# Will this change to a Trainium2 kernel pass its check?

The kernel runs 3 model parts in a row (internvit, dcn, santa) on the 8 cores of one Trainium2 chip. It is written with Tile and Bass and kept as a source tree under src/, which a build step joins into one file. The check builds it, runs it in the instruction-level simulator with the race detector on, and compares the outputs with a reference. The source before the change passes.

## The change

~~~diff
--- a/src/dcn/cross0.py
+++ b/src/dcn/cross0.py
@@ -1,7 +1,7 @@
 import concourse.bass as bass
 from src.dcn import config as cfg
 from src.dcn import weights
-from src.common.pe import accumulate
+from src.common.pe import accumulate, warm
 from src.common.types import ACT, ALU, BF16, P
 def product(k, f, bank, w, rhs, n):
     for m in range(2):
@@ -56,6 +56,7 @@
     pp = k.arena.pp
     with k.flows.section("dcn_first") as f:
         const = weights.columns(k, f, d, pp[0][:, 0, :].bitcast(BF16))
+        f.finish(f.pe.tick(warm(k, pp[1][:, 0, :], 36)), k.c.ones, pp[1])
         a = First(k, f, d, d.parts[0])
         a.cross(const)
         a.deep(const)
--- a/src/dcn/cross1.py
+++ b/src/dcn/cross1.py
@@ -2,7 +2,7 @@
 from src.dcn.cross0 import product, share
 from src.dcn.rows import turn_own
 from src.internvit.feed import down
-from src.internvit.mlp import share as vit_share
+from src.internvit.mlp import share_b
 from src.common.norm import statistics
 from src.common.pe import accumulate, turn
 from src.common.types import ACT, ALU, LOG_EXP, P
@@ -52,21 +52,21 @@
         out, _ = share(k, f, d.parts[1])
         out, shared = share(k, f, d.parts[2], *out)
         done = down(k, f, m, pp[3], None, range(8))
-        turned = turn_own(k, f, m.y0A, m.y0rA, pp[0][:, 0, :], *out)
         f.finish(done, m.hid, pp[3], k.stream.slot("down0"), k.stream.slot("down1"))
-        for o in (*out[2:], turned):
+        for o in out[2:]:
             f.finish(o, pp[0], pp[1])
         f.finish(a.read, d.cols2)
         f.finish(a.summed, pp[2], d.cols2)
         f.finish(a.kept, pp[2])
         f.finish(a.rows, k.c.identf)
-        f.finish(shared, k.stream.slot("d23"))
+        f.finish(shared, k.stream.slot("d23"), k.c.ident)
 def last_product(k, m):
     pp = k.arena.pp
     with k.flows.section("vit_last") as f:
         done = down(k, f, m, pp[3], None, range(8, 16))
         f.finish(done, m.hid, k.stream.slot("down2"), k.stream.slot("down3"))
-        vit_share(k, f, m, "B", pp[3], done, None)
+        share_b(k, f, m, pp[3], done)
+        f.finish(turn_own(k, f, m.y0A, m.y0rA, pp[0][:, 0, :]), pp[0])
 class PartB:
     def __init__(self, k, f, d, banks):
         self.d, self.b = d, Second(k, f, d, d.parts[1], *banks)
--- a/src/dcn/finish.py
+++ b/src/dcn/finish.py
@@ -34,8 +34,8 @@
     with k.flows.section("dcn_tokens") as f:
         bank = [pp[0][:, i, 0:P].bitcast(BF16).rearrange("p (m q) -> p m q", m=2) for i in range(2)]
         ready = normalize(k, f, d, p)
-        for b in range(2):
-            m, z = deep(k, f, d, p, b, pp[2][:, b, :], ready)
+        made = [deep(k, f, d, p, b, pp[2][:, b, :], ready) for b in range(2)]
+        for b, (m, z) in enumerate(made):
             f.pe.wait(m)
             t = f.pe.tick(turn(k, [bank[b][:, i, 0:96] for i in range(2)], blocks(p.y1[0:96, b, :], 2)))
             f.dve.wait(m)
--- a/src/internvit/half_b.py
+++ b/src/internvit/half_b.py
@@ -18,16 +18,16 @@
     with k.flows.section("vit_half_b") as f:
         xt, xb = prepare(k, f, v, m, pp[3][:, 1, :].bitcast(BF16).rearrange("p (k q) -> p k q", k=8))
         a = Half(k, f, v, m, "A", pp[0][:, 1, 0:128], f.dve)
-        bank = pp[0][:, 0, :].rearrange("p (k q) -> p k q", k=8)
+        banks = [pair[:, 0, 0:256].rearrange("p (k q) -> p k q", k=4) for pair in (pp[0], pp[3])]
         f.dve.wait(xb)
-        between = {2: [lambda: a.project(bank, range(0, 4))], 4: [lambda: a.project(bank, range(4, 8)), a.residual], 7: [a.mean]}
-        att.stage(f, 3, False, v.mixb, between)
+        half = lambda i: [lambda: a.project(banks[i], range(4 * i, 4 * i + 4)), lambda: a.residual(range(4 * i, 4 * i + 4))]
+        att.stage(f, 3, False, v.mixb, {2: half(0), 4: half(1), 7: [a.mean]})
         k.stream.issue(f, "d23", xt)
         a.center()
         att.invert(f, 3, 0)
         a.variance(lambda: att.invert(f, 3, 1))
         att.divide(f, 3, v.mixb)
-        f.pe.tick(warm(k, pp[3][:, 0, :], 60))
+        f.pe.tick(warm(k, pp[3][:, 0, :], 96))
         a.finish()
         a.carry()
         f.finish(att.mixfree[1], v.mixb, v.rc, pp[1])
--- a/src/internvit/mlp.py
+++ b/src/internvit/mlp.py
@@ -2,7 +2,7 @@
 from src.internvit import config as cfg
 from src.internvit.feed import Up, down
 from src.internvit.norm2 import Half
-from src.common.types import ALU, GELU, LOG_EXP, wide
+from src.common.types import ACT, ALU, GELU, LOG_EXP, wide
 def first(k, v, m, fold):
     nc, pp = k.nc, k.arena.pp
     k.pid = nc.vector.partition_id()
@@ -14,7 +14,7 @@
             up.part(g)
             up.gelu(g)
             if g == 0:
-                k.stream.issue(f, "sd0", up.done[0])
+                k.stream.issue(f, "su2", up.done[0])
             if g == 1:
                 o = b.project(pp[3][:, 0, :].rearrange("p (k q) -> p k q", k=8))
                 f.finish(o, v.gotB, k.stream.slot("wo0"), k.stream.slot("wo1"))
@@ -35,7 +35,7 @@
         f.finish(b.carried, m.rsB, m.cB, m.x2B, v.xb, m.db)
         f.finish(up.out[3], pp[0], pp[1])
         done = down(k, f, m, pp[2], up.out)
-        share(k, f, m, "A", pp[2], done, b.carried)
+        share_a(k, f, m, pp[2], done, b.carried)
         f.finish(done, m.hid, *(k.stream.slot(f"down{j}") for j in range(4)))
 def second_up(k, m, beside):
     pp = k.arena.pp
@@ -50,17 +50,33 @@
 def used_up(k, flag):
     with k.flows.section("vit_used_up") as f:
         f.finish(f.pool.tick(k.nc.gpsimd.memset(flag[:], 1.0)), flag)
-def share(k, f, m, h, pair, done, carried):
+def share_a(k, f, m, pair, done, carried):
     nc = k.nc
     out = pair[:].rearrange("p b (m q) -> p (b m) q", m=4)
     ls = wide(k.late.block(cfg.N + "ls_m", cfg.KB), cfg.OWN)
-    c, x2, s = (getattr(m, n + h) for n in ("c", "x2", "s"))
+    c, x2, s = m.cA, m.x2A, m.sA
     f.dve.wait(done, carried)
     f.finish(f.dve.tick(nc.vector.tensor_mul(s[:], out[:, :, 64:128], ls)), s)
     t = f.dve.tick(nc.vector.tensor_mul(c[:], out[:, :, 0:64], ls))
     f.dve.wait(t)
     o = f.dve.tick(nc.vector.tensor_add(c[:], c[:], x2[:]))
     f.finish(o, c, x2, pair, k.late.cols)
+def share_b(k, f, m, pair, done):
+    nc, dve, act = k.nc, [], []
+    for bank in (0, 1):
+        mine, his = slice(4 * bank, 4 * bank + 4), range(4 - 4 * bank, 8 - 4 * bank)
+        out = [pair[:, i, :].rearrange("p (m q) -> p m q", m=4) for i in (bank, 1 - bank)]
+        f.dve.wait(done, *act)
+        ls = wide(k.late.block(cfg.N + "ls_m", cfg.KB)[:, mine], cfg.OWN)
+        dve.append(f.dve.tick(nc.vector.tensor_mul(m.cB[:, mine, :], out[0][:, :, 0:64], ls)))
+        f.act.wait(done, *dve[:bank])
+        for i, j in enumerate(his):
+            ins = nc.scalar.activation(m.sB[:, j, :], out[1][:, i, 64:128], ACT.Identity, scale=k.late.col(cfg.N + "ls_m", j))
+        act.append(f.act.tick(ins))
+    f.finish(dve[1], m.cB, pair, k.late.cols)
+    f.finish(act[1], m.sB, pair, k.late.cols)
+def residual_b(k, f, m):
+    f.finish(f.dve.tick(k.nc.vector.tensor_add(m.cB[:], m.cB[:], m.x2B[:])), m.cB, m.x2B)
 def total_a(k, m):
     with k.flows.section("vit_total_A") as f:
         for p, q in PARTS.items():
--- a/src/internvit/norm2.py
+++ b/src/internvit/norm2.py
@@ -1,7 +1,7 @@
 from src.internvit import config as cfg
 from src.common.norm import center, column_sums, inverse_root
 from src.common.pe import accumulate
-from src.common.types import P, wide
+from src.common.types import ALU, P, wide
 class Half:
     def __init__(self, k, f, v, m, name, stats, helper):
         self.k, self.f, self.v, self.m, self.stats, self.helper = k, f, v, m, stats, helper
@@ -14,19 +14,20 @@
     def project(self, bank, blocks=range(cfg.KB)):
         f, k = self.f, self.k
         w = [k.stream.view("wo0"), k.stream.view("wo1")]
-        for m in blocks:
-            ins = accumulate(k, bank[:, m, :], ((w[j // 4][:, j % 4, m * P : (m + 1) * P], self.got[:, j, :]) for j in range(cfg.KB)))
+        for i, m in enumerate(blocks):
+            ins = accumulate(k, bank[:, i, :], ((w[j // 4][:, j % 4, m * P : (m + 1) * P], self.got[:, j, :]) for j in range(cfg.KB)))
         self.projected, self.bank = f.pe.tick(ins), bank
         return self.projected
-    def residual(self):
+    def residual(self, blocks=range(cfg.KB)):
         f, nc, v = self.f, self.k.nc, self.v
         f.dve.wait(self.projected)
-        m = f.dve.tick(nc.vector.tensor_mul(self.c[:], self.bank, self.wide("ls_a")))
-        f.dve.wait(m)
-        self.x2m = f.dve.tick(nc.vector.tensor_add(self.x2[:], self.c[:], v.xb[:, :, self.s]))
+        for i, m in enumerate(blocks):
+            ins = nc.vector.scalar_tensor_tensor(self.x2[:, m, :], self.bank[:, i, :], self.k.late.col(cfg.N + "ls_a", m), v.xb[:, m, self.s], ALU.mult, ALU.add)
+        self.x2m = f.dve.tick(ins)
         self.helper.wait(self.x2m)
         copy = nc.scalar.copy if self.helper is f.act else self.helper.eng.tensor_copy
-        self.xhm = self.helper.tick(copy(self.xh[:], self.x2[:]))
+        b = slice(blocks[0], blocks[-1] + 1)
+        self.xhm = self.helper.tick(copy(self.xh[:, b, :], self.x2[:, b, :]))
     def mean(self):
         self.summed = column_sums(self.k, self.f, self.stats[:, 0:64], self.xh, self.xhm)
     def center(self):
--- a/src/santa/mlp.py
+++ b/src/santa/mlp.py
@@ -1,6 +1,7 @@
 import concourse.bass as bass
 from src.dcn.cross1 import PartB
 from src.dcn.rows import turn_own
+from src.internvit.mlp import residual_b
 from src.santa.down import down
 from src.santa.up import Norm, spread, up
 def run_up(k, s, d, vm):
@@ -16,6 +17,7 @@
         between = {2: [lambda: marks.extend(part.rest())], 5: [own]}
         hid = up(k, f, s, norm, banks, between)
         f.sp.wait(norm.h[4])
+        residual_b(k, f, vm)
         f.dve.wait(*turned)
         for half, y0r in (("A", vm.y0rA), ("B", vm.y0rB)):
             m = f.dve.tick(nc.vector.tensor_copy(s.every0[half][:, 0], y0r[:]))
--- a/src/santa/up.py
+++ b/src/santa/up.py
@@ -39,6 +39,7 @@
             work()
     for j in range(12, 16):
         norm.block(j)
+    k.stream.ready(f.pe, "su3")
     out = []
     for bank in range(4):
         for m in (2 * bank, 2 * bank + 1):
~~~

## Review

The change renames the stream issue of sd0 to su2 and adds a ready call for su3. Which lines of src/ name the stream slots, issues, views and ready calls?

~~~text
$ grep -rnE 'stream\.|"s[ud][0-9]"|"wo[01]"|"d23"' src
src/internvit/norm2.py:16:        w = [k.stream.view("wo0"), k.stream.view("wo1")]
src/internvit/feed.py:11:        w = [k.stream.view(f"up{g // 2 * 2 + i}") for i in range(2)]
src/internvit/feed.py:26:        w = k.stream.view(f"down{j // 4}")
src/internvit/mlp.py:17:                k.stream.issue(f, "sd0", up.done[0])
src/internvit/mlp.py:20:                f.finish(o, v.gotB, k.stream.slot("wo0"), k.stream.slot("wo1"))
src/internvit/mlp.py:31:        f.finish(up.done[3], m.hA, *(k.stream.slot(f"up{j}") for j in range(4)))
src/internvit/mlp.py:39:        f.finish(done, m.hid, *(k.stream.slot(f"down{j}") for j in range(4)))
src/internvit/mlp.py:48:        f.finish(up.done[3], m.hB, *(k.stream.slot(f"up{j}") for j in range(4)))
src/internvit/half_b.py:25:        k.stream.issue(f, "d23", xt)
src/internvit/half_b.py:35:        f.finish(a.projected, k.stream.slot("wo0"), k.stream.slot("wo1"))
src/internvit/enter.py:10:        k.stream.issue(f, "d1")
src/dcn/config.py:7:    return out + [("d23", [(rows("w_d2"), (2, 1024)), (rows("w_d3"), (8, 256))])]
src/dcn/cross0.py:19:        m = product(k, f, self.z[0], k.stream.view("c0"), self.rhs, 8)
src/dcn/cross0.py:31:        m = product(k, f, self.z[1], k.stream.view("d1"), self.rhs, 8)
src/dcn/cross0.py:40:    nc, pp, w, out = k.nc, k.arena.pp, k.stream.view("d23", 0), []
src/dcn/cross0.py:68:        f.finish(z0, k.stream.slot("c0"))
src/dcn/cross0.py:69:        f.finish(z1, k.stream.slot("d1"))
src/dcn/cross0.py:74:        f.finish(shared, k.stream.slot("d23"), k.c.ident)
src/dcn/finish.py:14:    w3, out, r = k.stream.view("d23", 1), bank[0 : p.rows, 0:256], slice(0, p.rows)
src/dcn/finish.py:29:    f.finish(z, p.h2all, d.bn, d.bd3, k.c.ident, k.stream.slot("d23"))
src/dcn/finish.py:50:        f.finish(z, p.h2all, d.bn, d.bd3, k.stream.slot("d23"))
src/dcn/weights.py:6:        w = k.stream.view(key)
src/dcn/weights.py:7:        k.stream.ready(f.dve, key)
src/dcn/weights.py:9:        f.finish(m, k.stream.slot(key))
src/dcn/cross1.py:16:        z = product(k, f, self.z1, k.stream.view("c1"), lambda j: p.x1all[:, j // 2, j % 2, :], 16)
src/dcn/cross1.py:17:        f.finish(z, p.x1all, k.stream.slot("c1"))
src/dcn/cross1.py:56:        f.finish(done, m.hid, pp[3], k.stream.slot("down0"), k.stream.slot("down1"))
src/dcn/cross1.py:63:        f.finish(shared, k.stream.slot("d23"))
src/dcn/cross1.py:68:        f.finish(done, m.hid, k.stream.slot("down2"), k.stream.slot("down3"))
src/setup.py:17:    k.stream.plan(vit.loads(ins) + dcn.loads(ins) + santa.loads(ins), SLOTS)
src/santa/down.py:5:    w = [k.stream.view(f"sd{j}") for j in range(4)]
src/santa/mlp.py:11:        k.stream.issue(f, "sd3", rows)
src/santa/mlp.py:32:        f.end(s.h, k.c.identf, k.c.ident, *(k.stream.slot(f"su{j}") for j in range(4)), lanes=("pe",))
src/santa/mlp.py:40:        f.finish(z, s.hid, *(k.stream.slot(f"sd{j}") for j in range(4)))
src/santa/up.py:30:    w = [k.stream.view(f"su{j}") for j in range(4)]
~~~

The slots are planned in src/setup.py line 17, and stream.issue appears for sd0, d23, d1 and sd3. Where is the stream class?

~~~text
$ grep -rnE 'def (issue|ready|plan|slot|view|finish|end|tick|wait|section|warm|turn|turn_own|accumulate)\b|^class ' src
src/internvit/norm2.py:5:class Half:
src/internvit/norm2.py:42:    def finish(self):
src/internvit/feed.py:4:class Up:
src/internvit/attend.py:6:class Attend:
src/internvit/qkv.py:5:class Project:
src/internvit/ln1.py:80:class Turn:
src/dcn/parts.py:4:class Part:
src/dcn/rows.py:2:def turn_own(k, f, y, rows, bank, *free):
src/dcn/cross0.py:10:class First:
src/dcn/cross1.py:9:class Second:
src/dcn/cross1.py:33:    def turn(self, *free):
src/dcn/cross1.py:70:class PartB:
src/common/params.py:2:class Pack:
src/common/params.py:15:    def turn(self, f, loaded, psum):
src/common/arena.py:13:class Arena:
src/common/flow.py:4:class Lane:
src/common/flow.py:7:    def tick(self, ins):
src/common/flow.py:11:    def wait(self, *marks):
src/common/flow.py:16:class Flow:
src/common/flow.py:25:    def finish(self, mark, *tensors):
src/common/flow.py:27:    def end(self, *tensors, lanes=ENGINES):
src/common/flow.py:31:class Flows:
src/common/flow.py:38:    def section(self, name):
src/common/stream.py:1:class Stream:
src/common/stream.py:7:    def plan(self, loads, slots):
src/common/stream.py:11:    def slot(self, key):
src/common/stream.py:13:    def view(self, key, part=0):
src/common/stream.py:19:    def issue(self, flow, upto, credit=None):
src/common/stream.py:28:    def ready(self, lane, key):
src/common/exchange.py:5:class Line:
src/common/exchange.py:39:class Exchange:
src/common/pe.py:2:def accumulate(k, out, terms, **flags):
src/common/pe.py:7:def turn(k, out, src, exact=False):
src/common/pe.py:15:def warm(k, bank, n):
src/common/kernel.py:6:class Kernel:
src/santa/up.py:16:class Norm:
src/build.py:43:class Module:
~~~

The stream class is in src/common/stream.py. What do issue, ready and view wait for and record there?

~~~text
$ cat -n src/common/stream.py | sed -n '1,60p'
1	class Stream:
2	    def __init__(self, tc, arena):
3	        self.arena = arena
4	        self.sems = [tc.alloc_semaphore(f"slot_{i}") for i in range(len(arena.ring))]
5	        self.keys, self.loads, self.slots, self.marks = [], {}, {}, {}
6	        self.next = 0
7	    def plan(self, loads, slots):
8	        for (key, parts), slot in zip(loads, slots, strict=True):
9	            self.keys.append(key)
10	            self.loads[key], self.slots[key] = parts, slot
11	    def slot(self, key):
12	        return self.arena.ring[self.slots[key]]
13	    def view(self, key, part=0):
14	        at = 0
15	        for i, (_, (a, b)) in enumerate(self.loads[key]):
16	            if i == part:
17	                return self.slot(key)[:, at : at + a * b].rearrange("p (a b) -> p a b", a=a)
18	            at += a * b
19	    def issue(self, flow, upto, credit=None):
20	        flow.sp.wait(credit)
21	        last = self.keys.index(upto)
22	        while self.next <= last:
23	            key = self.keys[self.next]
24	            for part, (src, _) in enumerate(self.loads[key]):
25	                self.marks[key] = flow.load(flow.sp, self.sems[self.slots[key]], self.view(key, part), src)
26	            flow.finish(self.marks[key], self.slot(key))
27	            self.next += 1
28	    def ready(self, lane, key):
29	        lane.wait(self.marks[key])
~~~

The earlier list placed the plan call in src/setup.py line 17. What slots and tiles are set up there?

~~~text
$ cat -n src/setup.py | sed -n '1,60p'
1	from types import SimpleNamespace
2	from src.common import consts
3	from src.common.params import Pack
4	from src.dcn import config as dcn
5	from src.dcn import plan as dplan
6	from src.dcn.parts import PARTS, Part
7	from src.internvit import config as vit
8	from src.internvit import plan as vplan
9	from src.santa import config as santa
10	from src.santa import plan as splan
11	SLOTS = [*range(19), 0, 1, 9]
12	def setup(k):
13	    sem, ins = k.tc.alloc_semaphore, k.ins
14	    some = lambda name, n: [sem(f"{name}{i}") for i in range(n)]
15	    k.sems = SimpleNamespace(x=some("x", 4), own=some("own", 2), w=some("w", 3), early=sem("early"), late=sem("late"), tail=sem("tail"))
16	    consts.make(k)
17	    k.stream.plan(vit.loads(ins) + dcn.loads(ins) + santa.loads(ins), SLOTS)
18	    place, over = k.arena.place, k.arena.over_slots
19	    v, m, d, s = place("vit", vplan.ENTER), place("mlp", vplan.MLP), place("dcn", dplan.PLACES), place("santa", splan.PLACES)
20	    more = [(d, place("dcn2", dplan.LATER)), (d, over("dcn3", dplan.OVER_UP, 2, 4)), (d, over("dcn4", dplan.OVER_C0, 10))]
21	    more += [(s, place("santa2", splan.OVER_Y)), (s, over("santa3", splan.OVER_UP, 2, 4))]
22	    more += [(s, over(f"santa_{n}", places, n)) for n, places in splan.OVER_SLOTS.items()]
23	    for layer, tensors in more:
24	        vars(layer).update(vars(tensors))
25	    for n in ("y2a", "y2b", "every2a", "every2b"):
26	        setattr(s, n, [getattr(s, n + i) for i in "01"])
27	    d.parts = [Part(d, *p) for p in PARTS]
28	    s.every0, s.every1 = ({p: getattr(s, n + p) for p in parts} for n, parts in (("every0", "AB"), ("every1", "ABC")))
29	    v.xs = [getattr(v, f"xs{i}") for i in range(4)]
30	    k.late = Pack(k, vit.LATE, v.pk1, v.cols1, v.cols1b)
31	    k.tail = Pack(k, dcn.COLUMNS + santa.COLUMNS, d.pk2, d.cols2)
32	    return v, m, d, s
33	def arrivals(v, m, d, s):
34	    parts = [getattr(p, n) for n in ("yT", "x1all", "d2got", "stall", "h2all") for p in d.parts]
35	    return [v.srall, v.gotA, v.gotB, *(getattr(m, n + h) for n in "hg" for h in "AB"), d.flags, *parts, s.st3all, s.yall, *s.every0.values(), *s.every1.values(), s.got0, s.got1, *s.every2a, *s.every2b]
~~~

The kernel enters at src/main.py. What does it run there?

~~~text
$ cat -n src/main.py | sed -n '1,80p'
1	from concourse import mybir
2	from src import schedule
3	from src.common.kernel import Kernel
4	E = mybir.EngineType
5	ENGINES = (E.PE, E.Activation, E.DVE, E.Pool, E.SP)
6	ALL8 = ("core_a", "core_b", "hbm")
7	COLS = (None, ALL8)
8	VEC = (ALL8,)
9	def input_shard_spec():
10	    spec = {}
11	    for n in "qkv":
12	        spec["internvit_w_" + n] = COLS
13	        spec["internvit_b_" + n] = VEC
14	    for n in ("c0", "c1", "d1", "d2", "d3"):
15	        spec["dcn_w_" + n] = COLS
16	        spec["dcn_b_" + n] = VEC
17	    spec.update(internvit_w_up=(None, "hbm"), internvit_b_up=("hbm",), internvit_w_down=("hbm", None))
18	    spec.update(dcn_g_n=VEC, dcn_b_n=VEC, dcn_w_d2=(ALL8, None))
19	    spec.update(santa_w_up=COLS, santa_b_up=VEC, santa_w_down=(ALL8, None))
20	    return spec
21	def tile_stack_internvit_dcn_santa_kernel(tc, ins, outs):
22	    with Kernel(tc, ins, outs) as k, tc.manual_schedule(engines=set(ENGINES)):
23	        schedule.run(k)
~~~

src/main.py line 23 runs schedule.run. In what order do the changed sections run?

~~~text
$ cat -n src/schedule.py | sed -n '1,80p'
1	import concourse.bass as bass
2	from src.common.types import P
3	from src.dcn import cross0, cross1, finish, weights
4	from src.internvit import enter, half_b, ln1
5	from src.internvit import mlp as vmlp
6	from src.internvit.attend import Attend
7	from src.outputs import store
8	from src.santa import config as santa
9	from src.santa import mlp as smlp
10	from src.santa.down import reduce
11	from src.setup import arrivals, setup
12	def run(k):
13	    v, m, d, s = setup(k)
14	    pp, tiles = k.arena.pp, arrivals(v, m, d, s)
15	    att = Attend(k, v, (pp[0], pp[3]), [pp[2][:, i, :] for i in range(2)], [pp[1][:, i, :] for i in range(2)])
16	    ln1.padding(k, v)
17	    with k.x.line(len(tiles), [t[:] for t in tiles]) as line:
18	        internvit(k, line, v, m, d, s, att)
19	        dcn(k, line, m, d, s)
20	        tokens(k, line, m, d, s)
21	def internvit(k, line, v, m, d, s, att):
22	    ln1.statistics(k, v)
23	    line.gather(v.srall[0 : ln1.ROWS], v.sr[0 : ln1.ROWS], "R p c -> S p R c")
24	    enter.run(k, v, att)
25	    enter.to_owners(line, v.mixa, v.gotA)
26	    half_b.run(k, v, m, att)
27	    enter.to_owners(line, v.mixb, v.gotB)
28	    line.to_sibling(m.hA[:, 1], m.hA[:, 0])
29	    vmlp.first(k, v, m, lambda f: weights.fold(k, f))
30	    line.to_sibling(m.hB[:, 1], m.hB[:, 0])
31	    line.to_sibling(m.gA[:], m.sA[:])
32	    vmlp.second_up(k, m, lambda f: small_loads(k, f, d, s))
33	    vmlp.total_a(k, m)
34	    for p in d.parts:
35	        line.gather(p.yT, getattr(m, "y0A" + p.name), "R p j q -> S p R j q")
36	    vmlp.used_up(k, d.flag)
37	    line.meet(d.flags, d.flag)
38	def dcn(k, line, m, d, s):
39	    a, b, c = d.parts
40	    x1 = lambda p: line.gather(p.x1all, p.x1h, "R p m c -> S p R m c")
41	    d2 = lambda p: line.swap(p.d2got, p.d2p, "R p s c -> s p R c")
42	    st = lambda p: line.gather(p.stall[0 : p.rows], p.st[0 : p.rows], "R p b c -> S p R b c")
43	    h2 = lambda p: line.gather(p.h2all, p.h2, "R p c -> S p R c")
44	    cross0.run(k, d)
45	    for send in (x1, d2):
46	        send(a)
47	    for p in (b, c):
48	        x1(p)
49	    cross1.run_a(k, d, m)
50	    for send in (h2, st):
51	        send(a)
52	    for p in (b, c):
53	        d2(p)
54	    finish.run_a(k, d, s)
55	    line.gather(s.st3all[0 : a.rows], d.st3[0 : a.rows], "R p b c -> S p R b c")
56	    line.gather(s.yall, d.y1T, "R p m t -> S p R m t")
57	    cross1.last_product(k, m)
58	    line.to_sibling(m.gB[:], m.sB[:])
59	    line.to_first(rows(s, a), own_rows(s, m, "A"))
60	    vmlp.total_b(k, m)
61	def small_loads(k, f, d, s):
62	    b_down = k.ins[santa.N + "b_down"]
63	    own = [(s.bd[:, P * i : P * i + P], b_down[bass.ds(k.spid * P + 1024 * i, P)]) for i in range(2)]
64	    f.finish(weights.load_rows(k, f, d, *own), s.bd)
65	def rows(s, p):
66	    every = s.every1[p.name]
67	    return lambda r: every[0 : p.rows, r], p.y1[0 : p.rows], every
68	def own_rows(s, m, half):
69	    every = s.every0[half]
70	    return lambda r: every[:, r], getattr(m, "y0r" + half)[:], every
71	def tokens(k, line, m, d, s):
72	    a, b, c = d.parts
73	    smlp.run_up(k, s, d, m)
74	    line.to_first(own_rows(s, m, "B"))
75	    for what in ("1A", "0A", "0B"):
76	        store(k, s, what)
77	    line.gather(b.h2all, b.h2, "R p c -> S p R c")
78	    line.gather(b.stall[0 : b.rows], b.st[0 : b.rows], "R p b c -> S p R b c")
79	    cross1.run_c(k, d)
80	    line.gather(c.h2all, c.h2, "R p c -> S p R c")
~~~

The stream grep showed the issue of sd0 at src/internvit/mlp.py line 17. Which sections of this file read or write s, c and x2 of half B?

~~~text
$ cat -n src/internvit/mlp.py | sed -n '1,80p'
1	from src.dcn.parts import COLUMNS as PARTS
2	from src.internvit import config as cfg
3	from src.internvit.feed import Up, down
4	from src.internvit.norm2 import Half
5	from src.common.types import ALU, GELU, LOG_EXP, wide
6	def first(k, v, m, fold):
7	    nc, pp = k.nc, k.arena.pp
8	    k.pid = nc.vector.partition_id()
9	    with k.flows.section("vit_mlp_a") as f:
10	        nc.scalar.preload_act_table_set(GELU)
11	        b = Half(k, f, v, m, "B", pp[3][:, 1, 0:128], f.dve)
12	        up = Up(k, f, m, "A")
13	        for g in range(4):
14	            up.part(g)
15	            up.gelu(g)
16	            if g == 0:
17	                k.stream.issue(f, "sd0", up.done[0])
18	            if g == 1:
19	                o = b.project(pp[3][:, 0, :].rearrange("p (k q) -> p k q", k=8))
20	                f.finish(o, v.gotB, k.stream.slot("wo0"), k.stream.slot("wo1"))
21	                b.residual()
22	            if g == 2:
23	                b.mean()
24	                b.center()
25	        nc.scalar.preload_act_table_set(LOG_EXP)
26	        b.variance()
27	        b.finish()
28	        b.carry()
29	        fold(f)
30	        nc.scalar.preload_act_table_set(GELU)
31	        f.finish(up.done[3], m.hA, *(k.stream.slot(f"up{j}") for j in range(4)))
32	        f.finish(b.rsm, pp[3], k.c.eps6)
33	        f.finish(b.sqm, m.xhB)
34	        f.finish(b.varied, m.xhB, m.sqB, m.rsB, k.c.ones)
35	        f.finish(b.carried, m.rsB, m.cB, m.x2B, v.xb, m.db)
36	        f.finish(up.out[3], pp[0], pp[1])
37	        done = down(k, f, m, pp[2], up.out)
38	        share(k, f, m, "A", pp[2], done, b.carried)
39	        f.finish(done, m.hid, *(k.stream.slot(f"down{j}") for j in range(4)))
40	def second_up(k, m, beside):
41	    pp = k.arena.pp
42	    with k.flows.section("vit_up_b") as f:
43	        beside(f)
44	        up = Up(k, f, m, "B")
45	        for g in range(4):
46	            up.part(g)
47	            up.gelu(g)
48	        f.finish(up.done[3], m.hB, *(k.stream.slot(f"up{j}") for j in range(4)))
49	        f.finish(up.out[3], m.hid, k.late.cols, pp[0], pp[1])
50	def used_up(k, flag):
51	    with k.flows.section("vit_used_up") as f:
52	        f.finish(f.pool.tick(k.nc.gpsimd.memset(flag[:], 1.0)), flag)
53	def share(k, f, m, h, pair, done, carried):
54	    nc = k.nc
55	    out = pair[:].rearrange("p b (m q) -> p (b m) q", m=4)
56	    ls = wide(k.late.block(cfg.N + "ls_m", cfg.KB), cfg.OWN)
57	    c, x2, s = (getattr(m, n + h) for n in ("c", "x2", "s"))
58	    f.dve.wait(done, carried)
59	    f.finish(f.dve.tick(nc.vector.tensor_mul(s[:], out[:, :, 64:128], ls)), s)
60	    t = f.dve.tick(nc.vector.tensor_mul(c[:], out[:, :, 0:64], ls))
61	    f.dve.wait(t)
62	    o = f.dve.tick(nc.vector.tensor_add(c[:], c[:], x2[:]))
63	    f.finish(o, c, x2, pair, k.late.cols)
64	def total_a(k, m):
65	    with k.flows.section("vit_total_A") as f:
66	        for p, q in PARTS.items():
67	            y = getattr(m, "y0A" + p)
68	            ins = f.dve.tick(k.nc.vector.tensor_tensor(y[:], m.cA[:, :, q], m.gA[:, :, q], ALU.add))
69	            f.finish(ins, y)
70	        ins = f.dve.tick(k.nc.vector.tensor_tensor(m.y0A[:], m.cA[:], m.gA[:], ALU.add))
71	        f.finish(ins, m.y0A, m.cA, m.gA)
72	def total_b(k, m):
73	    with k.flows.section("vit_total_B") as f:
74	        f.finish(f.pool.tick(k.nc.gpsimd.tensor_tensor(m.y0B[:], m.cB[:], m.gB[:], ALU.add)), m.cB, m.gB, m.y0B)
~~~

Open hazards: the moved load su3 against its read, and x2B added later. What stands around the issue of sd3 in src/santa/mlp.py?

~~~text
$ cat -n src/santa/mlp.py | sed -n '1,60p'
1	import concourse.bass as bass
2	from src.dcn.cross1 import PartB
3	from src.dcn.rows import turn_own
4	from src.santa.down import down
5	from src.santa.up import Norm, spread, up
6	def run_up(k, s, d, vm):
7	    pp, nc = k.arena.pp, k.nc
8	    with k.flows.section("santa_up") as f:
9	        part, turned = PartB(k, f, d, [pp[3][:, 0, :], pp[3][:, 1, :], pp[3][:, 0, :]]), []
10	        rows = spread(k, f, s, pp[2], part.product)
11	        k.stream.issue(f, "sd3", rows)
12	        norm = Norm(k, f, s, rows, pp[2])
13	        banks = [pp[i // 2][:, i % 2, :].rearrange("p (m q) -> p m q", m=2) for i in range(4)]
14	        own = lambda: turned.append(turn_own(k, f, vm.y0B, vm.y0rB, pp[3][:, 1, :], *marks))
15	        marks = []
16	        between = {2: [lambda: marks.extend(part.rest())], 5: [own]}
17	        hid = up(k, f, s, norm, banks, between)
18	        f.sp.wait(norm.h[4])
19	        f.dve.wait(*turned)
20	        for half, y0r in (("A", vm.y0rA), ("B", vm.y0rB)):
21	            m = f.dve.tick(nc.vector.tensor_copy(s.every0[half][:, 0], y0r[:]))
22	            f.finish(m, s.every0[half], y0r)
23	        blocks = s.yall[:].rearrange("p r m t -> p (r m) t")
24	        for i in range(2):
25	            m = f.dve.tick(nc.vector.tensor_copy(s.res[:, i : i + 1, :], blocks[:, bass.ds(k.pid + 8 * i, 1), :]))
26	        f.finish(m, s.res, s.yall)
27	        for mark in (*marks, *turned):
28	            f.finish(mark, pp[3])
29	        f.finish(norm.last, pp[2], s.mv, s.st3all)
30	        f.finish(norm.h[15], s.tt, s.rs, k.c.eps5)
31	        f.finish(hid[-1], pp[0], pp[1], s.hid, k.tail.cols)
32	        f.end(s.h, k.c.identf, k.c.ident, *(k.stream.slot(f"su{j}") for j in range(4)), lanes=("pe",))
33	def run_down(k, s):
34	    pp = k.arena.pp
35	    with k.flows.section("santa_down") as f:
36	        banks = [pp[2 + i // 2][:, i % 2, :] for i in range(4)]
37	        z, last = down(k, f, s, banks)
38	        for m in last:
39	            f.finish(m, pp[2], pp[3])
40	        f.finish(z, s.hid, *(k.stream.slot(f"sd{j}") for j in range(4)))
~~~

The diff adds a ready call for su3 in src/santa/up.py before the products for j 12 to 15. Where does that file read the four views of su?

~~~text
$ cat -n src/santa/up.py | sed -n '1,65p'
1	from src.santa import config as cfg
2	from src.common.norm import aggregate, inverse_root
3	from src.common.types import ACT, ALU, GELU, P
4	def spread(k, f, s, bank, beside):
5	    nc, c = k.nc, k.c
6	    m = aggregate(k, f, [s.mv[0:96, b, :] for b in range(2)], [s.st3all[0:96, :, b, :] for b in range(2)])
7	    r = inverse_root(k, f, s.rs[0:96], s.mv[0:96, :, 1], c.eps5[0:96], m)
8	    nc.scalar.preload_act_table_set(GELU)
9	    beside()
10	    f.pe.wait(m, r)
11	    for i in range(2):
12	        for b in range(2):
13	            col = s.mv[0:96, b, 0:1] if i == 0 else s.rs[0:96, b : b + 1]
14	            ins = nc.tensor.matmul(bank[:, i, 96 * b : 96 * b + 96], col.broadcast_to([96, P]), c.identf[0:96, 0:96], start=b == 0, stop=b == 1, skip_group_check=True)
15	    return f.pe.tick(ins)
16	class Norm:
17	    def __init__(self, k, f, s, spread, rows):
18	        self.k, self.f, self.s, self.spread, self.rows, self.h = k, f, s, spread, rows, {}
19	    def block(self, j):
20	        k, f, s, nc = self.k, self.f, self.s, self.k.nc
21	        t = s.tt[:, j % 4, :]
22	        f.dve.wait(self.spread, self.h.get(j - 4))
23	        m = f.dve.tick(nc.vector.tensor_tensor(t, s.yall[:, j // 2, j % 2, :], self.rows[:, 0, 0:192], ALU.subtract))
24	        f.dve.wait(m)
25	        m = self.last = f.dve.tick(nc.vector.tensor_tensor(t, t, self.rows[:, 1, 0:192], ALU.mult))
26	        f.act.wait(m)
27	        self.h[j] = f.act.tick(nc.scalar.activation(s.h[:, j, :], t, ACT.Identity, bias=k.tail.col(cfg.N + "b_m", j), scale=k.tail.col(cfg.N + "g_m", j)))
28	def up(k, f, s, norm, banks, between):
29	    nc = k.nc
30	    w = [k.stream.view(f"su{j}") for j in range(4)]
31	    def mul(m, j):
32	        return nc.tensor.matmul(banks[m // 2][:, m % 2, 0:192], w[j // 4][:, j % 4, m * P : (m + 1) * P], s.h[:, j, :], start=j == 0 and m % 2 == 0, stop=j == 15, skip_group_check=True)
33	    for j in range(12):
34	        norm.block(j)
35	        f.pe.wait(norm.h[j])
36	        for m in range(8):
37	            mul(m, j)
38	        for work in between.get(j, ()):
39	            work()
40	    for j in range(12, 16):
41	        norm.block(j)
42	    out = []
43	    for bank in range(4):
44	        for m in (2 * bank, 2 * bank + 1):
45	            for j in range(12, 16):
46	                f.pe.wait(norm.h[j])
47	                ins = mul(m, j)
48	        f.act.wait(f.pe.tick(ins))
49	        for m in (2 * bank, 2 * bank + 1):
50	            out.append(f.act.tick(nc.scalar.activation(s.hid[:, m, :], banks[bank][:, m % 2, 0:192], ACT.Gelu_apprx_tanh, bias=k.tail.col(cfg.N + "b_up", m))))
51	    return out
~~~

The schedule runs total_b at line 60 of src/schedule.py before smlp.run_up at line 73, yet the diff adds x2B to cB inside run_up. src/setup.py line 19 places the tensors of the internvit plan. Where do cB and x2B lie in the work area?

~~~text
$ cat -n src/internvit/plan.py | sed -n '1,80p'
1	from src.common.types import BF16, F32
2	ENTER = {
3	    "xnT": ([8, 1024], BF16, 0),
4	    **{f"xs{i}": ([2, 1024], BF16, 16384 + 4096 * i) for i in range(4)},
5	    "rsb": ([2, 512], F32, 32768),
6	    "xl": ([1024], BF16, 36864),
7	    "pT": ([4, 512], BF16, 81920),
8	    "rc": ([512], F32, 86016),
9	    "wraw": ([3, 8, 128], BF16, 38912),
10	    "ws": ([3, 8, 128], BF16, 45056),
11	    "qa": ([2, 1024], BF16, 51200),
12	    "ka": ([2, 1024], BF16, 55296),
13	    "va": ([2, 8, 128], BF16, 59392),
14	    "srall": ([8, 128], BF16, 63488),
15	    "mixa": ([512], BF16, 63488),
16	    "mixb": ([512], BF16, 64512),
17	    "gotA": ([8, 64], BF16, 65536),
18	    "gotB": ([8, 64], BF16, 66560),
19	    "xo": ([1024], BF16, 67584),
20	    "xb": ([8, 128], F32, 69632),
21	    "lift": ([384], BF16, 69632),
22	    "head": ([384], BF16, 70400),
23	    "tail": ([384], F32, 71168),
24	    "sr": ([128], BF16, 72704),
25	    "bsel": ([8, 9], BF16, 72960),
26	    "rscol": ([8], F32, 73120),
27	    "lnv": ([1], F32, 73152),
28	    "t9": ([3, 3], BF16, 73184),
29	    "pk1": ([128], BF16, 73984),
30	    "gain": ([8], F32, 74496),
31	    "gb": ([2, 8], BF16, 74592),
32	    "cols1": ([64], F32, 74656),
33	    "cols1b": ([64], BF16, 74912),
34	    "brow": ([3, 128], BF16, 75168),
35	    "st6": ([2, 6], F32, 76000),
36	    "mr": ([3], F32, 76064),
37	    "mneg": ([2, 4, 72], BF16, 76512),
38	}
39	MLP = {
40	    "hA": ([2, 8, 64], BF16, 79872),
41	    "xhA": ([8, 64], BF16, 49152),
42	    "xhB": ([8, 64], BF16, 82944),
43	    "sqA": ([8, 64], BF16, 50176),
44	    "sqB": ([8, 64], BF16, 84992),
45	    "rsA": ([64], F32, 73728),
46	    "rsB": ([64], F32, 86272),
47	    "x2A": ([8, 64], F32, 40960),
48	    "cA": ([8, 64], F32, 43008),
49	    "x2B": ([8, 64], F32, 45056),
50	    "cB": ([8, 64], F32, 47104),
51	    "sA": ([8, 64], BF16, 49152),
52	    "sB": ([8, 64], BF16, 50176),
53	    "hid": ([16, 128], BF16, 51200),
54	    "y0AA": ([8, 24], BF16, 59392),
55	    "y0AB": ([8, 24], BF16, 59776),
56	    "y0AC": ([8, 16], BF16, 60160),
57	    "y0A": ([8, 64], BF16, 60416),
58	    "y0rA": ([512], BF16, 59392),
59	    "y0B": ([8, 64], BF16, 60416),
60	    "y0rB": ([512], BF16, 61440),
61	    "hB": ([2, 8, 64], BF16, 67584),
62	    "ob": ([8], F32, 77664),
63	    "db": ([8], F32, 77696),
64	    "gA": ([8, 64], BF16, 77824),
65	    "gB": ([8, 64], BF16, 78848),
66	}
~~~

src/setup.py lines 19 and 20 place the tensors of src/dcn/plan.py. Which of its tensors lie over x2B or cB?

~~~text
$ cat -n src/dcn/plan.py | sed -n '1,60p'
1	from src.common.types import BF16, F32
2	PER = {"A": 24, "B": 24, "C": 16}
3	def parts(name, shape, dtype, *at):
4	    return {name + p: (shape(per, per // 16 + per // 24), dtype, a) for (p, per), a in zip(PER.items(), at, strict=True)}
5	PLACES = {
6	    **parts("yT", lambda n, b: [8, 8, n], BF16, 0, 3072, 6144),
7	    **parts("own", lambda n, b: [2, 8 * n], BF16, 55296, 56064, 56832),
8	    **parts("x1", lambda n, b: [2, 8 * n], F32, 57344, 63488, 62464),
9	    **parts("x1h", lambda n, b: [2, 8 * n], BF16, 65536, 66304, 67072),
10	    **parts("h1", lambda n, b: [2, 8 * n], BF16, 67584, 68352, 44544),
11	    "flag": ([1], F32, 69120),
12	    "gn": ([256], BF16, 69632),
13	    "bn": ([256], BF16, 70144),
14	    "bd3": ([256], BF16, 70656),
15	    "pk2": ([128], BF16, 72192),
16	    "cols2": ([47], F32, 72448),
17	    "flags": ([8, 1], F32, 76256),
18	    **parts("stall", lambda n, b: [8, b, 6], F32, 76512, 76896, 73152),
19	    "st3": ([2, 6], F32, 77280),
20	    **parts("st", lambda n, b: [b, 6], F32, 77376, 77440, 77344),
21	    **parts("mv", lambda n, b: [b, 2], F32, 77504, 77536, 77632),
22	    **parts("rs", lambda n, b: [b], F32, 77568, 77600, 77792),
23	    "bc0": ([2], F32, 77728),
24	    **parts("h2all", lambda n, b: [8, 8 * n], BF16, 79872, 82944, 86016),
25	}
26	OVER_UP = {
27	    **parts("x1all", lambda n, b: [8, 2, 8 * n], BF16, 0, 6144, 12288),
28	    **parts("d2got", lambda n, b: [8, 8 * n], BF16, 16384, 19456, 22528),
29	    **parts("d2p", lambda n, b: [8, 8 * n], BF16, 24576, 27648, 30720),
30	}
31	OVER_C0 = {
32	    **parts("x2", lambda n, b: [2, 8 * n], F32, 0, 1536, 3072),
33	    "xpA": ([2, 256], F32, 4096),
34	    "xpB": ([2, 256], F32, 6144),
35	}
36	LATER = {
37	    **parts("y1", lambda n, b: [b, 256], BF16, 40960, 41984, 43008),
38	    **parts("h2", lambda n, b: [8 * n], BF16, 43520, 43904, 44288),
39	    "xpC": ([1, 256], F32, 63488),
40	    "y1T": ([2, 192], BF16, 49152),
41	}
~~~

The stream order needs the key list of the last group in src/setup.py line 17. In which order do su and sd keys come, and with how many parts each?

~~~text
$ cat -n src/santa/config.py | sed -n '1,40p'
1	N = "santa_"
2	EPS = 1e-5
3	T = 192
4	COLUMNS = [N + n for n in ("g_m", "b_m", "b_up")]
5	def loads(ins):
6	    rows = lambda n: ins[N + n].rearrange("(k p) c -> p k c", p=128)
7	    out = [(f"su{j}", [(rows("w_up")[:, 4 * j : 4 * j + 4, :], (4, 1024))]) for j in range(4)]
8	    return out + [(f"sd{j}", [(rows("w_down")[:, 2 * j : 2 * j + 2, :], (2, 2048))]) for j in range(4)]
~~~

x2B at 45056 to 47104 and cB to 49152 are not covered by any listed dcn place, so the late add is computed on intact bytes but after total_b. What does the check of the changed kernel return?

## Verdict

1. The residual add of half B moves from share (src/internvit/mlp.py 62, in vit_last) to residual_b in santa_up. Before, cB held product plus x2B when total_b read it. Now schedule.py line 60 runs total_b (y0B = cB + gB, mlp.py 74) before run_up at line 73. residual_b changes cB after its reader, and y0B feeds turn_own (santa/mlp.py 14) without x2B. x2B at 45056 to 47104 is intact, since h1C ends at 44544 + 512 = 45056, so this is no bad read. This weighs most and fires.
2. su3 now loads in santa_up. The credit rows is a tensor tick ahead of it, ready precedes the uses of j 12 to 15, and mul for j below 12 reads su0 to su2. Closed.

Forecast: wrong values.

## The check

~~~text
tile_stack_internvit_dcn_santa.py: 37 modules, 1642 lines
Relative error of output 0 in the simulator: 6.297e-01
Relative error of output 1 in the simulator: 4.486e-03
Relative error of output 2 in the simulator: 5.110e-03
E   AssertionError: relative error 6.297325e-01 > 2e-2 in output 0
E   assert 0.6297325135861 < 0.02
1 failed
~~~

## Finding the cause

The check returned a relative error of 6.297e-01 in output 0, with outputs 1 and 2 within the limit, so it fails by values. Does the addition of x2B in vit_last, before total_b, bring output 0 back within the limit?

The message names output 0, relative error 6.297e-01 against a limit of 2e-2. The change took the add of x2B out of the old share, which ran in vit_last, and put it as residual_b into santa_up. src/schedule.py calls last_product at line 57, total_b at line 60 and run_up only at line 73. total_b computes y0B = cB + gB, so cB still holds only the down product times ls_m; the later cB += x2B has no later reader. turn_own in run_up turns y0B into y0rB, which is then sent to the first core, so the rows of half B lack the residual. Taking the add of x2B out of the old share in vit_last set this off.

~~~diff
--- a/src/dcn/cross1.py
+++ b/src/dcn/cross1.py
@@ -2,7 +2,7 @@
 from src.dcn.cross0 import product, share
 from src.dcn.rows import turn_own
 from src.internvit.feed import down
-from src.internvit.mlp import share_b
+from src.internvit.mlp import residual_b, share_b
 from src.common.norm import statistics
 from src.common.pe import accumulate, turn
 from src.common.types import ACT, ALU, LOG_EXP, P
@@ -65,7 +65,7 @@
     with k.flows.section("vit_last") as f:
         done = down(k, f, m, pp[3], None, range(8, 16))
         f.finish(done, m.hid, k.stream.slot("down2"), k.stream.slot("down3"))
-        share_b(k, f, m, pp[3], done)
+        residual_b(k, f, m, share_b(k, f, m, pp[3], done))
         f.finish(turn_own(k, f, m.y0A, m.y0rA, pp[0][:, 0, :]), pp[0])
 class PartB:
     def __init__(self, k, f, d, banks):
--- a/src/internvit/mlp.py
+++ b/src/internvit/mlp.py
@@ -75,7 +75,9 @@
         act.append(f.act.tick(ins))
     f.finish(dve[1], m.cB, pair, k.late.cols)
     f.finish(act[1], m.sB, pair, k.late.cols)
-def residual_b(k, f, m):
+    return dve[1]
+def residual_b(k, f, m, ready):
+    f.dve.wait(ready)
     f.finish(f.dve.tick(k.nc.vector.tensor_add(m.cB[:], m.cB[:], m.x2B[:])), m.cB, m.x2B)
 def total_a(k, m):
     with k.flows.section("vit_total_A") as f:
--- a/src/santa/mlp.py
+++ b/src/santa/mlp.py
@@ -1,7 +1,6 @@
 import concourse.bass as bass
 from src.dcn.cross1 import PartB
 from src.dcn.rows import turn_own
-from src.internvit.mlp import residual_b
 from src.santa.down import down
 from src.santa.up import Norm, spread, up
 def run_up(k, s, d, vm):
@@ -17,7 +16,6 @@
         between = {2: [lambda: marks.extend(part.rest())], 5: [own]}
         hid = up(k, f, s, norm, banks, between)
         f.sp.wait(norm.h[4])
-        residual_b(k, f, vm)
         f.dve.wait(*turned)
         for half, y0r in (("A", vm.y0rA), ("B", vm.y0rB)):
             m = f.dve.tick(nc.vector.tensor_copy(s.every0[half][:, 0], y0r[:]))
~~~

The build and the run should finish without a race, and output 0 should fall below the limit of 2e-2, likely to about 5e-3 like the other two. The send of sB still waits for the scalar engine's mark of share_b, not for the add of x2B.

~~~text
tile_stack_internvit_dcn_santa.py: 37 modules, 1642 lines
Relative error of output 0 in the simulator: 2.665e-03
Relative error of output 1 in the simulator: 4.486e-03
Relative error of output 2 in the simulator: 5.110e-03
1 passed
~~~

The fix was run again with one part left out at a time (lines of the changed kernel):
- src/dcn/cross1.py:5: needed; without it: E   NameError: name 'residual_b' is not defined
- src/dcn/cross1.py:68: needed; without it: E   AssertionError: relative error 6.297325e-01 > 2e-2 in output 0
- src/internvit/mlp.py:78: needed; without it: E   TypeError: internvit_mlp__residual_b() takes 3 positional arguments but 4 were given
- src/santa/mlp.py:4: not needed, the check passes without it.
- src/santa/mlp.py:20: needed; without it: E   TypeError: internvit_mlp__residual_b() missing 1 required positional argument: 'ready'

What is left of the fix, which passes:

~~~diff
--- a/src/dcn/cross1.py
+++ b/src/dcn/cross1.py
@@ -2,7 +2,7 @@
 from src.dcn.cross0 import product, share
 from src.dcn.rows import turn_own
 from src.internvit.feed import down
-from src.internvit.mlp import share_b
+from src.internvit.mlp import residual_b, share_b
 from src.common.norm import statistics
 from src.common.pe import accumulate, turn
 from src.common.types import ACT, ALU, LOG_EXP, P
@@ -65,7 +65,7 @@
     with k.flows.section("vit_last") as f:
         done = down(k, f, m, pp[3], None, range(8, 16))
         f.finish(done, m.hid, k.stream.slot("down2"), k.stream.slot("down3"))
-        share_b(k, f, m, pp[3], done)
+        residual_b(k, f, m, share_b(k, f, m, pp[3], done))
         f.finish(turn_own(k, f, m.y0A, m.y0rA, pp[0][:, 0, :]), pp[0])
 class PartB:
     def __init__(self, k, f, d, banks):
--- a/src/internvit/mlp.py
+++ b/src/internvit/mlp.py
@@ -75,7 +75,9 @@
         act.append(f.act.tick(ins))
     f.finish(dve[1], m.cB, pair, k.late.cols)
     f.finish(act[1], m.sB, pair, k.late.cols)
-def residual_b(k, f, m):
+    return dve[1]
+def residual_b(k, f, m, ready):
+    f.dve.wait(ready)
     f.finish(f.dve.tick(k.nc.vector.tensor_add(m.cB[:], m.cB[:], m.x2B[:])), m.cB, m.x2B)
 def total_a(k, m):
     with k.flows.section("vit_total_A") as f:
--- a/src/santa/mlp.py
+++ b/src/santa/mlp.py
@@ -17,7 +17,6 @@
         between = {2: [lambda: marks.extend(part.rest())], 5: [own]}
         hid = up(k, f, s, norm, banks, between)
         f.sp.wait(norm.h[4])
-        residual_b(k, f, vm)
         f.dve.wait(*turned)
         for half, y0r in (("A", vm.y0rA), ("B", vm.y0rB)):
             m = f.dve.tick(nc.vector.tensor_copy(s.every0[half][:, 0], y0r[:]))
~~~

## Why

The changed kernel fails by values: output 0 has a relative error of 6.297e-01 against a limit of 2e-2. The change took the add of x2B to cB out of the half B share in vit_last and placed it, as residual_b, in santa_up. In src/schedule.py, total_b (line 60) comes before run_up (line 73). total_b forms y0B from cB and gB, so y0B lacked x2B, and turn_own in src/santa/mlp.py turned that y0B into y0rB. With residual_b called in vit_last after share_b, the check passes, output 0 at 2.665e-03; with that call at line 68 of src/dcn/cross1.py left out, 6.297325e-01 returns. In the source before the change and in the version that passed, x2B is added to cB before total_b reads cB; in the failing version the add came after that read.

Read before the verdict: src/common/stream.py:1-60, src/setup.py:1-60, src/main.py:1-80, src/schedule.py:1-80, src/internvit/mlp.py:1-80, src/santa/mlp.py:1-60, src/santa/up.py:1-65, src/internvit/plan.py:1-80, src/dcn/plan.py:1-60, src/santa/config.py:1-40.
